# Will this change to a Trainium2 kernel pass its check?

The kernel runs 3 model parts in a row (gemma1b, dsv2, olmo1) on the 8 cores of one Trainium2 chip. It is written with Tile and Bass and kept as a source tree under src/, which a build step joins into one file. The check builds it, runs it in the instruction-level simulator with the race detector on, and compares the outputs with a reference. The source before the change passes.

## The change

~~~diff
--- a/src/common/stream.py
+++ b/src/common/stream.py
@@ -5,13 +5,19 @@
     def __init__(self, k, depth=16):
         self.k, self.depth, self.count = k, depth, 0
         self.ring = [k.tc.alloc_semaphore(f"stream{i}") for i in range(depth)]
-    def load(self, out, in_, after=(), run=None):
+        self.issued = []
+    def load(self, out, in_, after=(), run=None, ahead=None):
         sp = self.k.sp
         sp.wait(after)
         turn, slot = divmod(self.count, self.depth)
         self.count += 1
         if turn:
             sp.wait(Mark(self.ring[slot], 16 * turn))
+        if ahead:
+            sp.wait(self.issued[-ahead])
         sp.eng.dma_start(out=out, in_=in_, **({"max_dma_last_dim": run} if run else {})).then_inc(self.ring[slot], 16)
-        return Mark(self.ring[slot], 16 * (turn + 1))
+        self.issued.append(Mark(self.ring[slot], 16 * (turn + 1)))
+        return self.issued[-1]
+    def pieces(self, pairs, after=(), run=None, ahead=None):
+        return [self.load(out, in_, after, run, ahead) for out, in_ in pairs]
 
--- a/src/dsv2/inputs.py
+++ b/src/dsv2/inputs.py
@@ -12,13 +12,15 @@
     kv, raw = tiles(k.ins["dsv2_w_kv"], 0, 16), k.sb["d_wkv_raw"]
     k.m["d_wkv_raw"] = [k.stream.load(raw[:, :, 0:128], kv[:, :, bass.ds((k.sp_pid // 2) * 128, 128)], after),
                         k.stream.load(raw[:, :, 128:192], kv[:, :, 512:576])]
-def load_tiles(k, name, k0, k1, after=()):
+def load_tiles(k, name, k0, k1, after=(), ahead=None):
     out = {"w_q": "d_wq_raw", "w_lift": "d_lift", "w_o": "d_wo"}[name]
-    k.m.setdefault(("loaded", out), []).append(k.stream.load(k.sb[out][:, k0:k1, :], tiles(k.ins[f"dsv2_{name}"], k0, k1), after))
-def load_up(k, name, k0, after=()):
-    k1 = k0 + 4
-    out = k.sb[f"d_{name}"][:, FF * k0 : FF * k1].rearrange("p (k c) -> p k c", c=FF)
-    k.m.setdefault(f"d_{name}", []).append(k.stream.load(out, tiles(k.ins[f"dsv2_w_{name}"], k0, k1), after))
+    step = 4 if ahead else k1 - k0
+    pairs = [(k.sb[out][:, i : i + step, :], tiles(k.ins[f"dsv2_{name}"], i, i + step)) for i in range(k0, k1, step)]
+    k.m.setdefault(("loaded", out), []).append(k.stream.pieces(pairs, after, ahead=ahead))
+def load_up(k, name, after=(), ahead=None):
+    out = k.sb[f"d_{name}"][:, 0 : 16 * FF].rearrange("p (k c) -> p k c", c=FF)
+    src = tiles(k.ins[f"dsv2_w_{name}"], 0, 16)
+    k.m[f"d_{name}"] = k.stream.pieces([(out[:, i, :], src[:, i, :]) for i in range(16)], after, ahead=ahead)
 def pad(k, after):
     k.pool.wait(after)
     for name in ("d_gate", "d_up"):
@@ -27,9 +29,11 @@
     for rows in (slice(32, 64), slice(64, 128)):
         k.pool.wait(k.pool.last)
         k.m["d_down zeros"] = k.pool.done(k.nc.gpsimd.memset(k.sb["d_down"][rows, 5, :], 0.0))
-def load_down(k, hidden, after):
-    for j in hidden:
+def load_down(k, after, ahead=None):
+    pairs = []
+    for j in range(6):
         rows = 128 if j < 5 else HIDDEN[5][1]
-        src = k.ins["dsv2_w_down"][128 * j : 128 * j + rows, :]
-        k.m.setdefault("d_down", []).append(k.stream.load(k.sb["d_down"][0:rows, j, :], src, [after, k.m["folded"], k.m["d_down zeros"]], run=1024))
+        for cols in (slice(0, 1024), slice(1024, 2048)):
+            pairs.append((k.sb["d_down"][0:rows, j, cols], k.ins["dsv2_w_down"][128 * j : 128 * j + rows, cols]))
+    k.m["d_down"] = k.stream.pieces(pairs, [after, k.m["folded"], k.m["d_down zeros"]], run=1024, ahead=ahead)
 
--- a/src/phases/dsv2.py
+++ b/src/phases/dsv2.py
@@ -15,18 +15,11 @@
     lift.values(k, g, d)
     lift.scale_keys(k, g, 0, a)
     lift.scale_keys(k, g, 1, b)
-def stream_for_mlp(k, part):
-    if part == 0:
-        inputs.load_up(k, "gate", 0, [k.m["y", 0].ready, k.m["x1", 2], k.m["y_attn", 1]])
-        inputs.load_up(k, "gate", 4, k.m["y", 1].ready)
-        inputs.load_up(k, "gate", 8, k.m["yr", 1].ready)
-    elif part == 1:
-        inputs.load_tiles(k, "w_o", 0, 16, k.m["kvT", 0].ready)
-        for name, k0 in (("gate", 12), ("up", 0), ("up", 4), ("up", 8)):
-            inputs.load_up(k, name, k0)
-        inputs.load_up(k, "up", 12, k.m["d_mix", 0])
-    else:
-        inputs.load_down(k, range(6), k.m["xg", 0])
+def stream_for_mlp(k):
+    inputs.load_up(k, "gate", [k.m["x1", 2], k.m["y_attn", 1], k.m["w parts", 1].read], 3)
+    inputs.load_tiles(k, "w_o", 0, 16, ahead=2)
+    inputs.load_up(k, "up", ahead=3)
+    inputs.load_down(k, (), 2)
 def first_half(k):
     project.latents(k, 0, 4)
     late_end(k)
@@ -53,7 +46,6 @@
     attend.scores(k, 1, 0, 4)
     attend.scores(k, 1, 1, 5)
     out.send(k, 0, 2)
-    stream_for_mlp(k, 2)
     finish.spread_rows(k, 1)
     mlp.zero_rows(k)
     attend.softmax(k, 1, (4, 5))
@@ -66,8 +58,7 @@
     attend.mix(k, 1, 0, 0)
     attend.mix(k, 1, 1, 1)
 def dsv2_attention(k):
-    stream_for_mlp(k, 0)
+    stream_for_mlp(k)
     first_half(k)
-    stream_for_mlp(k, 1)
     second_half(k)
 
--- a/src/phases/mlp.py
+++ b/src/phases/mlp.py
@@ -1,4 +1,5 @@
 from src.common import act_tables
+from src.common.warm import warm
 from src.dsv2 import fold
 from src.dsv2 import inputs as d_inputs
 from src.gemma1b import attend, finish, inputs, mlp, out
@@ -45,10 +46,11 @@
         if n > 2:
             fold.fold_tile(k, "wq", n - 3)
     d_inputs.zero_down(k)
-    late(k, 0)
+    warm(k, 6, 6)
     finish.start(k, 0, 7)
     fold.fold_tile(k, "wq", 3)
     finish.end(k, 0, 4)
+    late(k, 0)
     late(k, 1)
     finish.send(k, 0, 5)
     fold.fold_tile(k, "wq", 4)
~~~

## Review

The change moves the dsv2 loads of gate, w_o, up and down into one stream_for_mlp call at the start of dsv2_attention and drops several waits. This search asks where the SBUF tiles d_gate, d_up, d_down, d_wo and the other raw names are placed or used across src/.

~~~text
$ grep -rnE 'd_gate|d_up|d_down|d_wo|d_wq_raw|d_lift|"loaded"' src
src/olmo1/inputs.py:14:def load_wo(k, after):
src/gemma1b/inputs.py:38:def load_up(k, name, part, k0, k1, after=()):
src/gemma1b/inputs.py:42:def load_down(k, k0, k1, after=()):
src/phases/last.py:43:    inputs.load_wo(k, k.m["d_mix", 1].read)
src/phases/mlp.py:7:    inputs.load_up(k, "w_up", 1, 0, 9, k.m["hT", 0])
src/phases/mlp.py:10:    inputs.load_down(k, 0, 3)
src/phases/mlp.py:11:    inputs.load_down(k, 3, 7)
src/phases/mlp.py:28:        9: [lambda: fold.fold_tile(k, "wkv", 4), lambda: fold.fold_lift(k, 0)],
src/phases/mlp.py:29:        10: [lambda: fold.fold_tile(k, "wkv", 5), lambda: fold.fold_lift(k, 1)],
src/phases/mlp.py:30:        11: [lambda: fold.fold_tile(k, "wkv", 6), lambda: fold.fold_lift(k, 2)],
src/phases/mlp.py:31:        12: [lambda: fold.fold_tile(k, "wkv", 7), lambda: fold.fold_lift(k, 3)],
src/phases/attention.py:26:        inputs.load_up(k, "w_gate", 0, k0, k0 + 3)
src/phases/attention.py:29:        inputs.load_up(k, "w_up", 0, k0, k0 + 3)
src/phases/attention.py:120:    inputs.load_up(k, "w_up", 0, 6, 9, k.m["w parts", 0].ready)
src/phases/attention.py:121:    inputs.load_up(k, "w_gate", 1, 0, 9)
src/phases/dsv2.py:20:        inputs.load_up(k, "gate", 0, [k.m["y", 0].ready, k.m["x1", 2], k.m["y_attn", 1]])
src/phases/dsv2.py:21:        inputs.load_up(k, "gate", 4, k.m["y", 1].ready)
src/phases/dsv2.py:22:        inputs.load_up(k, "gate", 8, k.m["yr", 1].ready)
src/phases/dsv2.py:26:            inputs.load_up(k, name, k0)
src/phases/dsv2.py:27:        inputs.load_up(k, "up", 12, k.m["d_mix", 0])
src/phases/dsv2.py:29:        inputs.load_down(k, range(6), k.m["xg", 0])
src/dsv2/inputs.py:16:    out = {"w_q": "d_wq_raw", "w_lift": "d_lift", "w_o": "d_wo"}[name]
src/dsv2/inputs.py:17:    k.m.setdefault(("loaded", out), []).append(k.stream.load(k.sb[out][:, k0:k1, :], tiles(k.ins[f"dsv2_{name}"], k0, k1), after))
src/dsv2/inputs.py:18:def load_up(k, name, k0, after=()):
src/dsv2/inputs.py:24:    for name in ("d_gate", "d_up"):
src/dsv2/inputs.py:29:        k.m["d_down zeros"] = k.pool.done(k.nc.gpsimd.memset(k.sb["d_down"][rows, 5, :], 0.0))
src/dsv2/inputs.py:30:def load_down(k, hidden, after):
src/dsv2/inputs.py:34:        k.m.setdefault("d_down", []).append(k.stream.load(k.sb["d_down"][0:rows, j, :], src, [after, k.m["folded"], k.m["d_down zeros"]], run=1024))
src/dsv2/mlp.py:17:    return [_product(k, g, j, w, bank) for w, bank in zip(("d_gate", "d_up"), banks)]
src/dsv2/mlp.py:40:    k.pe.wait(k.m["d_down"], k.m["d_hid", g], k.banks.free[bank])
src/dsv2/mlp.py:44:            t = mm(k, y[:, s, :], sb["d_down"][:, j, 128 * m : 128 * m + 128], sb[f"d_hid{g}"][:, j, :], j == 0, j == 5, mark=j == 5)
src/dsv2/plan.py:5:    row("C", 0, ("d_wq", [128, 9, 384], BF), ("d_wkv", [128, 9, 192], BF), ("d_lift", [128, 4, 512], BF), ("d_wo", [128, 16, 256], BF),
src/dsv2/plan.py:6:        ("d_down", [128, 6, 2048], BF))
src/dsv2/plan.py:7:    at = row("C", 24704, ("d_wq_raw", [128, 16, 384], BF), ("d_wkv_raw", [128, 16, 192], BF))
src/dsv2/plan.py:8:    assert at <= k.sb.at["d_down"] + 5 * 4096
src/dsv2/plan.py:9:    row("A", 0, ("d_gate", [128, 16 * FF + PAD], BF), ("d_up", [128, 16 * FF + PAD], BF))
src/dsv2/fold.py:12:    temp, ready = sb[room][:, 0:n], [k.m.get(f"d_{what}_raw"), k.m.get(("loaded", f"d_{what}_raw")), k.m["gains"]]
src/dsv2/fold.py:23:def fold_lift(k, j):
src/dsv2/fold.py:24:    k.act.wait(k.m["loaded", "d_lift"], k.m["gains"])
src/dsv2/fold.py:25:    k.m["d_lift"] = activate(k, k.sb["d_lift"][:, j, :], k.sb["d_lift"][:, j, :], ACT.Copy, scale=k.g["d_c"][:, j : j + 1])
(46 lines in all)
~~~

The search puts d_down, d_wo and d_wq_raw in row C and d_gate, d_up in row A (src/dsv2/plan.py lines 5 to 9). Hazards to settle: row A and C bytes still live, ("w parts", 1) read, ("loaded") nesting, late(k, 0) banks, ring depth. What do the mlp phases do, and in which order?

~~~text
$ cat -n src/phases/mlp.py | sed -n '1,75p'
1	from src.common import act_tables
2	from src.dsv2 import fold
3	from src.dsv2 import inputs as d_inputs
4	from src.gemma1b import attend, finish, inputs, mlp, out
5	UP = ((0, 2), (1, 3))
6	def stream_for_dsv2(k):
7	    inputs.load_up(k, "w_up", 1, 0, 9, k.m["hT", 0])
8	    d_inputs.load_kv(k)
9	    d_inputs.load_tiles(k, "w_lift", 0, 4)
10	    inputs.load_down(k, 0, 3)
11	    inputs.load_down(k, 3, 7)
12	    d_inputs.load_tiles(k, "w_q", 0, 16, [k.m["head scale", "q", 1], k.m["xo"]])
13	def gemma1b_down(k, g, banks=(0, 1, 2)):
14	    for c in range(3):
15	        mlp.down_part(k, g, c, banks[c], c == 1)
16	def beside_up(k, n):
17	    return {
18	        0: [lambda: attend.turn_probs(k, 1, 4), lambda: attend.mix(k, 1, 5)],
19	        1: [lambda: out.partial(k, 1, (6, 7, 5))],
20	        2: [lambda: fold.turn_tables(k, 4)],
21	        9: [lambda: out.late_residual(k, 0, 4, 5)],
22	        11: [lambda: out.late_residual(k, 1, 4, 5)],
23	        12: [lambda: out.late_residual(k, 2, 4, 5)],
24	        13: [lambda: out.late_residual(k, 3, 4, 5)],
25	    }.get(n, []) + {
26	        7: [lambda: fold.fold_tile(k, "wkv", 0), lambda: fold.fold_tile(k, "wkv", 1)],
27	        8: [lambda: fold.fold_tile(k, "wkv", 2), lambda: fold.fold_tile(k, "wkv", 3)],
28	        9: [lambda: fold.fold_tile(k, "wkv", 4), lambda: fold.fold_lift(k, 0)],
29	        10: [lambda: fold.fold_tile(k, "wkv", 5), lambda: fold.fold_lift(k, 1)],
30	        11: [lambda: fold.fold_tile(k, "wkv", 6), lambda: fold.fold_lift(k, 2)],
31	        12: [lambda: fold.fold_tile(k, "wkv", 7), lambda: fold.fold_lift(k, 3)],
32	        13: [lambda: fold.fold_tile(k, "wkv", 8)],
33	    }.get(n, [])
34	def late(k, j):
35	    mlp.late_tile(k, 2, j, UP[j % 2])
36	def gemma1b_mlp(k):
37	    for n, (g, j) in enumerate([(g, j) for js in (range(4), range(4, 7)) for g in (0, 1) for j in js]):
38	        mlp.up_tile(k, g, j, UP[j % 2])
39	        for step in beside_up(k, n):
40	            step()
41	    act_tables.use(k, "exp")
42	    d_inputs.pad(k, [k.m["x1", 2], k.m["y_attn", 1]])
43	    for n, bank in enumerate((4, 5, 6, 7, 4, 5)):
44	        mlp.down_part(k, n // 3, n % 3, bank, n % 3 == 1)
45	        if n > 2:
46	            fold.fold_tile(k, "wq", n - 3)
47	    d_inputs.zero_down(k)
48	    late(k, 0)
49	    finish.start(k, 0, 7)
50	    fold.fold_tile(k, "wq", 3)
51	    finish.end(k, 0, 4)
52	    late(k, 1)
53	    finish.send(k, 0, 5)
54	    fold.fold_tile(k, "wq", 4)
55	    late(k, 2)
56	    finish.start(k, 1, 6)
57	    fold.fold_tile(k, "wq", 5)
58	    finish.end(k, 1, 7)
59	    fold.fold_tile(k, "wq", 6)
60	    late(k, 3)
61	    finish.send(k, 1, 4)
62	    for j in (7, 8):
63	        fold.fold_tile(k, "wq", j)
64	def late_end(k):
65	    act_tables.use(k, "gelu")
66	    for j in (4, 5, 6):
67	        late(k, j)
68	    mlp.late_gelu(k, 2)
69	    act_tables.use(k, "exp")
~~~

This search asks where the marks named in the old and new waits of the loads are set and used: w parts, y_attn, x1, y ready, kvT, xg, folded.

~~~text
$ grep -rnE 'w parts|y_attn|"x1"|"yr"|\["y"|"kvT"|"xg"|"folded"|d_mix"|"loaded"' src
src/gemma1b/mlp.py:53:        k.m["y", g] = k.exchange.scatter(sb[f"y_dst{g}"][:], src[:], "R (S t) c -> S (R t) c", after=[k.m["y part", g, i] for i in range(3)])
src/gemma1b/mlp.py:56:    k.pe.wait(k.m["y", g], k.m["sum8"], k.banks.free[bank])
src/gemma1b/plan.py:23:    at = row("D", 32768, ("xo", [128, KT, OWN], BF), ("x1", [128, KT, OWN], F32), ("nsq", [128, KT, OWN], BF), ("yg", [128, KT, OWN], F32))
src/gemma1b/finish.py:17:    k.m["y0b", g] = tt(k.dve, y, yg, sb["x1"][:, :, own(g)], ALU.add)
src/gemma1b/finish.py:26:    k.m["yr", g] = k.exchange.gather(sb[f"yr{g}"].bitcast(I32)[:].rearrange("p r a b -> p r (a b)"), src.bitcast(I32)[:].rearrange("p a b -> p (a b)"),
src/gemma1b/finish.py:39:    k.pool.wait(k.m["yr", g], k.m["up done", 2], k.pool.last)
src/gemma1b/out.py:19:    k.m["w parts", a] = k.exchange.scatter(sb[f"w_dst{a}"][:], src[:], "R (S q) c -> S (R q) c", after=parts)
src/gemma1b/out.py:21:    k.pe.wait(k.m["w parts", a], k.m["heads16"], k.m["heads8"], k.banks.free[bank])
src/gemma1b/out.py:26:    k.m["y_attn", a] = t
src/gemma1b/out.py:48:    sq = [squares(k, y[:, i], k.m["y_attn", a], _natural(sb["nsq"][:, :, cols], count)[:, i]) for i in range(count)]
src/gemma1b/out.py:64:    b = k.m["x1", g] = tt(k.dve, sb["x1"][:, :, t], yg, sb["xo"][:, :, t], ALU.add)
src/gemma1b/out.py:66:    k.m["x1 gained", g] = tt(k.dve, yg, sb["x1"][:, :, t], over_tokens(k.g["g_m"], EACH), ALU.mult)
src/gemma1b/out.py:69:    k.m["x1 sq", g] = squares(k, k.sb["x1"][:, :, own(g)], k.m["x1", g], norm_room(k, g)[0])
src/phases/last.py:43:    inputs.load_wo(k, k.m["d_mix", 1].read)
src/phases/mlp.py:42:    d_inputs.pad(k, [k.m["x1", 2], k.m["y_attn", 1]])
src/phases/attention.py:120:    inputs.load_up(k, "w_up", 0, 6, 9, k.m["w parts", 0].ready)
src/phases/dsv2.py:20:        inputs.load_up(k, "gate", 0, [k.m["y", 0].ready, k.m["x1", 2], k.m["y_attn", 1]])
src/phases/dsv2.py:21:        inputs.load_up(k, "gate", 4, k.m["y", 1].ready)
src/phases/dsv2.py:22:        inputs.load_up(k, "gate", 8, k.m["yr", 1].ready)
src/phases/dsv2.py:24:        inputs.load_tiles(k, "w_o", 0, 16, k.m["kvT", 0].ready)
src/phases/dsv2.py:27:        inputs.load_up(k, "up", 12, k.m["d_mix", 0])
src/phases/dsv2.py:29:        inputs.load_down(k, range(6), k.m["xg", 0])
src/dsv2/inputs.py:17:    k.m.setdefault(("loaded", out), []).append(k.stream.load(k.sb[out][:, k0:k1, :], tiles(k.ins[f"dsv2_{name}"], k0, k1), after))
src/dsv2/inputs.py:34:        k.m.setdefault("d_down", []).append(k.stream.load(k.sb["d_down"][0:rows, j, :], src, [after, k.m["folded"], k.m["d_down zeros"]], run=1024))
src/dsv2/mlp.py:6:    k.pe.wait(k.m["d_pad"], k.m[w], k.m["xg", g], k.banks.free[bank])
src/dsv2/mlp.py:54:        k.m["d_y", g, 0] = k.m["d_y", g, 1] = k.exchange.scatter(dst[:], src[:], "R p S i t -> S p R i t", after=[*parts, k.m["d_mix", 1]])
src/dsv2/project.py:11:    k.pe.wait(k.m["yr", g], k.m["d_wkv"], k.banks.free[bank])
src/dsv2/project.py:16:    k.dve.wait(t, k.m["yr", g])
src/dsv2/project.py:19:    k.m["kvT", g] = k.exchange.gather(sb[f"kvT{g}"][:].rearrange("p (r t) -> p r t", r=8), sb[f"kv_src{g}"][:], "R p t -> S p R t", after=[e])
src/dsv2/project.py:26:    k.pe.wait(k.m["yr", g], k.m["d_wq"], k.banks.free[bank])
src/dsv2/project.py:30:    k.dve.wait(t, k.m["yr", g])
src/dsv2/fold.py:12:    temp, ready = sb[room][:, 0:n], [k.m.get(f"d_{what}_raw"), k.m.get(("loaded", f"d_{what}_raw")), k.m["gains"]]
src/dsv2/fold.py:15:        k.act.wait(ready, k.m.get(("folded", room)))
src/dsv2/fold.py:22:    k.m["folded"] = k.m["folded", room] = k.m[f"d_{what}"] = a
src/dsv2/fold.py:24:    k.act.wait(k.m["loaded", "d_lift"], k.m["gains"])
src/dsv2/fold.py:44:    k.m["folded", "fold"] = t
src/dsv2/lift.py:11:        lane.wait(k.m["kvT", g])
src/dsv2/lift.py:15:    k.pe.wait(k.m["kvT", g], k.m["d_lift"], k.banks.free[bank])
src/dsv2/lift.py:33:    k.pe.wait(k.m["kvT", g], k.m["d_lift"], k.banks.free[bank])
src/dsv2/attend.py:13:    k.act.wait(k.m["y", 2].read if g else None)
(45 lines in all)
~~~

This read asks what the whole stream file says about the ring, the wait and the tiles helper.

~~~text
$ cat -n src/common/stream.py | sed -n '1,30p'
1	from src.common.lanes import Mark
2	def tiles(dram, k0, k1, p=128):
3	    return dram[p * k0 : p * k1, :].rearrange("(k p) c -> p k c", p=p)
4	class Stream:
5	    def __init__(self, k, depth=16):
6	        self.k, self.depth, self.count = k, depth, 0
7	        self.ring = [k.tc.alloc_semaphore(f"stream{i}") for i in range(depth)]
8	    def load(self, out, in_, after=(), run=None):
9	        sp = self.k.sp
10	        sp.wait(after)
11	        turn, slot = divmod(self.count, self.depth)
12	        self.count += 1
13	        if turn:
14	            sp.wait(Mark(self.ring[slot], 16 * turn))
15	        sp.eng.dma_start(out=out, in_=in_, **({"max_dma_last_dim": run} if run else {})).then_inc(self.ring[slot], 16)
16	        return Mark(self.ring[slot], 16 * (turn + 1))
~~~

The ring reuses a semaphore after its former value is met; Mark comes from src/common/lanes.py. How do wait and flat treat values and nesting?

~~~text
$ cat -n src/common/lanes.py | sed -n '1,40p'
1	class Mark:
2	    def __init__(self, sem, value):
3	        self.sem, self.value = sem, value
4	class Lane:
5	    def __init__(self, tc, eng, name):
6	        self.eng, self.name = eng, name
7	        self.sem = tc.alloc_semaphore(f"lane_{name}")
8	        self.count, self.seen = 0, {}
9	    def done(self, inst):
10	        inst.then_inc(self.sem, 1)
11	        self.count += 1
12	        self.last = Mark(self.sem, self.count)
13	        return self.last
14	    def wait(self, *marks):
15	        want = {}
16	        for m in flat(marks):
17	            if m.value > max(want.get(id(m.sem), (0,))[0], self.seen.get(id(m.sem), 0)):
18	                want[id(m.sem)] = (m.value, m.sem)
19	        for key, (value, sem) in want.items():
20	            self.eng.wait_ge(sem, value)
21	            self.seen[key] = value
22	def flat(marks):
23	    for m in marks:
24	        if m is None:
25	            continue
26	        if isinstance(m, (list, tuple)):
27	            yield from flat(m)
28	        else:
29	            yield m
~~~

The placement of every row A and C tile decides the overwrite hazards. This read asks where src/gemma1b/plan.py places the tiles of rows A, B, C and D.

~~~text
$ cat -n src/gemma1b/plan.py | sed -n '1,55p'
1	from src.common.kit import BF, F32
2	from src.gemma1b.config import EACH, FF, GROUPS, KT, OWN, PAD
3	BLOCK = 8704
4	def place(k):
5	    row = k.sb.row
6	    row("A", 0, ("x_tok", [128, 3, 1152], BF), ("xT", [128, 9, 384], BF), ("w_k", [128, 9, 256], BF), ("w_v", [128, 9, 256], BF),
7	        ("w_q", [128, 9, 256], BF), ("w_o", [128, 2, 1152], BF),
8	        *((f"w_{way}{a}", [128 - 64 * a, 1152], BF) for way in ("src", "dst") for a in (0, 1)))
9	    row("B", 0, ("w_gate", [128, KT * FF + PAD], BF), ("w_up", [128, KT * FF + PAD], BF), ("w_down", [128, 7, 1152], BF))
10	    row("B", 24576, *((f"y0_side{g}", [128, KT, 128], BF) for g in (0, 1)))
11	    row("D", 43712, ("y0_rows0", [128, 1152], BF))
12	    row("D", 58560, ("y0_rows1", [128, 768], BF))
13	    row("D", 59840, ("pairs", [128, 64], BF), ("pairs8", [64, 32], BF))
14	    k.sb.tiny("y0_rows2", [128, 384], BF)
15	    row("C", 22656, ("junk", [128, 3, 1152], BF), ("x48", [48, 1152], BF))
16	    at = row("D", 0, ("mask", [128, 2, 384], BF), ("cos", [128, 3, 128], BF), ("sin", [128, 3, 128], BF), ("head_gains", [1, 512], BF),
17	             ("ck", [128, 3, 256], F32), ("sk", [128, 3, 256], F32), ("cq", [128, 2, 256], F32), ("sq", [128, 2, 256], F32),
18	             ("kT", [128, 2, 384], BF), ("qT", [128, 2, 192], BF), ("v", [128, 3, 256], BF), ("t1", [128, 2, 256], F32),
19	             ("t2", [128, 2, 256], F32), ("kr", [128, 3, 256], BF), ("prob", [128, 2, 384], F32), ("probn", [128, 2, 384], BF),
20	             ("probT", [128, 3, 192], BF))
21	    at = row("D", at, ("mixT", [128, 2, 192], BF), ("cos_q", [128, 2, 128], BF), ("sin_q", [128, 2, 128], BF))
22	    assert at <= 32768
23	    at = row("D", 32768, ("xo", [128, KT, OWN], BF), ("x1", [128, KT, OWN], F32), ("nsq", [128, KT, OWN], BF), ("yg", [128, KT, OWN], F32))
24	    for g in range(GROUPS):
25	        at = row("D", at, (f"h_src{g}", [128, KT, EACH], BF), (f"yr_src{g}", [128, KT + 2, EACH], BF))
26	    at = row("D", at, ("y0_tok", [16, 1152], BF))
27	    assert at <= 43712
28	    for g in range(GROUPS):
29	        row("D", BLOCK * g + 4096, (f"y_src{g}", [128, 1152], BF), (f"y_dst{g}", [128, 1152], BF))
30	    row("D", BLOCK * 2, ("hT2", [128, 8, KT, EACH], BF), ("hid2", [128, 7, 128], BF), ("gate2", [128, 7, 128], BF))
31	    at = row("D", 43712, *((f"hT{g}", [128, 8, KT, EACH], BF) for g in (0, 1)), *((f"hid{g}", [128, 7, 128], BF) for g in (0, 1)),
32	             ("act1", [128, 2, 128], BF))
33	    assert at <= 58304
~~~

This read asks what src/gemma1b/out.py reads from w_dst and w parts, and when y_attn and x1 are marked.

~~~text
$ cat -n src/gemma1b/out.py | sed -n '1,75p'
1	from src.common.kit import ALU, F32
2	from src.common.norms import over_tiles, over_tokens, pooled_end, pooled_start, squares, token_scale
3	from src.common.ops import act_copy, copy, mm, tt
4	from src.gemma1b.attend import ROWS
5	from src.gemma1b.config import D, EACH, KT, OWN
6	def partial(k, a, banks):
7	    sb, n, src = k.sb, ROWS[a], k.sb[f"w_src{a}"]
8	    k.pe.wait(k.m["mixT", a], k.m["w_o"])
9	    parts = []
10	    for c, bank in enumerate(banks):
11	        k.pe.wait(k.banks.free[bank])
12	        cols, y = slice(384 * c, 384 * c + 384), k.banks.acc(bank, n, 384)
13	        for half in (0, 1):
14	            t = mm(k, y, sb["mixT"][:, half, 128 * a : 128 * a + n], sb["w_o"][:, half, cols], half == 0, half == 1, mark=half == 1)
15	        lane = k.act if c == 1 else k.dve
16	        lane.wait(t)
17	        e = k.banks.free[bank] = act_copy(k, src[:, cols], y) if c == 1 else copy(k.dve, src[:, cols], y)
18	        parts.append(e)
19	    k.m["w parts", a] = k.exchange.scatter(sb[f"w_dst{a}"][:], src[:], "R (S q) c -> S (R q) c", after=parts)
20	def over_heads(k, a, bank):
21	    k.pe.wait(k.m["w parts", a], k.m["heads16"], k.m["heads8"], k.banks.free[bank])
22	    n = ROWS[a] // 8
23	    out = k.banks.acc(bank, 128, 2 * KT * n).rearrange("p (r k t) -> p k r t", r=2, k=KT)
24	    for m in range(KT):
25	        t = mm(k, out[:, m], k.sb[f"w_dst{a}"][:, 128 * m : 128 * m + 128], k.sb["heads8" if a else "heads16"][:], True, True, mark=m == KT - 1)
26	    k.m["y_attn", a] = t
27	def own(g):
28	    return slice(EACH * g, EACH * g + EACH)
29	def norm_room(k, g):
30	    return k.sb["nsq"][:, :, own(g)], k.sb["yg"][:, :, own(g)]
31	def norm_start(k, g, y, ready, gain):
32	    sq, yg = norm_room(k, g)
33	    a = k.m["norm sq", g] = squares(k, y, ready, sq)
34	    k.dve.wait(a, k.m["gains"])
35	    k.m["norm gained", g] = tt(k.dve, yg, y, over_tokens(gain, EACH), ALU.mult)
36	    return k.m["norm gained", g]
37	def norm_end(k, g, bank):
38	    (sq, yg), scale = norm_room(k, g), k.sb["n_scale"][:, own(g)]
39	    c = token_scale(k, sq, k.m["norm sq", g], scale, D, bank)
40	    k.dve.wait(k.m["norm gained", g], c)
41	    return tt(k.dve, yg, yg, over_tiles(scale, KT), ALU.mult)
42	def _natural(x, count):
43	    return x.rearrange("p k (g t r) -> p g k t r", g=count, r=2)
44	def _gain_first(k, a, y_bank):
45	    sb, first, count = k.sb, 2 * a, 2 - a
46	    cols = slice(EACH * first, EACH * (first + count))
47	    y = k.banks.acc(y_bank, 128, 2 * KT * 8 * count).rearrange("p (r k g t) -> p g k t r", r=2, k=KT, g=count)
48	    sq = [squares(k, y[:, i], k.m["y_attn", a], _natural(sb["nsq"][:, :, cols], count)[:, i]) for i in range(count)]
49	    gain = k.g["g_a2"].unsqueeze(2).unsqueeze(3).to_broadcast([128, KT, EACH // 2, 2])
50	    k.dve.wait(sq, k.m["gains"])
51	    for i in range(count):
52	        out = _natural(sb["yg"][:, :, cols], count)[:, i]
53	        k.m["norm gained", first + i] = k.banks.free[y_bank] = tt(k.dve, out, y[:, i], gain, ALU.mult)
54	    return sq, cols
55	def first_norm(k, y_bank, bank):
56	    sq, cols = _gain_first(k, 0, y_bank)
57	    scale = k.sb.tiny("n_scale", [128, OWN], F32)[:, cols]
58	    k.m["scale1"] = token_scale(k, k.sb["nsq"][:, :, cols], sq, scale, D, bank)
59	def second_start(k, g, scale=None, ready=None):
60	    sb, t, (_, yg) = k.sb, own(g), norm_room(k, g)
61	    k.dve.wait(k.m["norm gained", g], ready or k.m["scale1"])
62	    a = tt(k.dve, yg, yg, over_tiles(sb["n_scale"][:, t] if scale is None else scale, KT), ALU.mult)
63	    k.dve.wait(a, k.m["xo"])
64	    b = k.m["x1", g] = tt(k.dve, sb["x1"][:, :, t], yg, sb["xo"][:, :, t], ALU.add)
65	    k.dve.wait(b)
66	    k.m["x1 gained", g] = tt(k.dve, yg, sb["x1"][:, :, t], over_tokens(k.g["g_m"], EACH), ALU.mult)
67	    return a
68	def second_squares(k, g):
69	    k.m["x1 sq", g] = squares(k, k.sb["x1"][:, :, own(g)], k.m["x1", g], norm_room(k, g)[0])
70	def _h(k, g, scale, ready):
71	    k.dve.wait(k.m["x1 gained", g], ready)
72	    k.m["h", g] = tt(k.dve, k.sb[f"h_src{g}"][:], norm_room(k, g)[1], over_tiles(scale, KT), ALU.mult)
73	    return k.m["h", g]
74	def send(k, g, after=()):
75	    k.m["hT", g] = k.exchange.gather(k.sb[f"hT{g}"][:], k.sb[f"h_src{g}"][:], "R p k t -> S p R k t", after=[k.m["h", g], *after])
~~~

Marks are plain semaphore thresholds, nesting is flattened, and d_up overlies gemma1b w_src and w_dst in zone A. This search asks where the exchange defines scatter and gather and what read and ready mean.

~~~text
$ grep -rnE '\.read\b|\.ready\b|def (scatter|gather)|class Exchange|read =|ready =' src
src/gemma1b/finish.py:8:    y, ready = total(k, g, bank)
src/gemma1b/finish.py:23:    ready = [k.m["y0 sq", g], k.m["twos"]]
src/gemma1b/finish.py:53:    k.m["y0 read"] = k.m["rows", "y0_2"].read
src/gemma1b/qkv.py:40:    ew, ew_ready = (sb["x_ew"], k.m["ew", i]) if what == "k" else (sb["q_ew"], k.m["q ew", i])
src/phases/last.py:15:        ready = mlp.up_products(k, g, 0, UP[0])
src/phases/last.py:43:    inputs.load_wo(k, k.m["d_mix", 1].read)
src/phases/attention.py:120:    inputs.load_up(k, "w_up", 0, 6, 9, k.m["w parts", 0].ready)
src/phases/dsv2.py:20:        inputs.load_up(k, "gate", 0, [k.m["y", 0].ready, k.m["x1", 2], k.m["y_attn", 1]])
src/phases/dsv2.py:21:        inputs.load_up(k, "gate", 4, k.m["y", 1].ready)
src/phases/dsv2.py:22:        inputs.load_up(k, "gate", 8, k.m["yr", 1].ready)
src/phases/dsv2.py:24:        inputs.load_tiles(k, "w_o", 0, 16, k.m["kvT", 0].ready)
src/common/exchange.py:4:class Exchange:
src/common/exchange.py:7:        self.all_read = []
src/common/exchange.py:12:        arrived, read = self.k.tc.alloc_semaphore(f"arrived{n}"), self.k.tc.alloc_semaphore(f"read{n}")
src/common/exchange.py:15:        mark.read = Mark(read, pool.eng.remote_dma_broadcast_local_sem_inc)
src/common/exchange.py:16:        mark.ready = after
src/common/exchange.py:17:        self.all_read.append(mark.read)
src/common/exchange.py:25:    def gather(self, out, in_, word=None, after=()):
src/common/exchange.py:27:    def scatter(self, out, in_, word, after=()):
src/dsv2/fold.py:12:    temp, ready = sb[room][:, 0:n], [k.m.get(f"d_{what}_raw"), k.m.get(("loaded", f"d_{what}_raw")), k.m["gains"]]
src/dsv2/attend.py:13:    k.act.wait(k.m["y", 2].read if g else None)
src/dsv2/attend.py:29:    k.act.wait(t, k.m["d_mix", 0].read if g else None)
~~~

This read asks which engine folds the raw weights, and what fold_tile and turn_tables read or write, since the down loads now start much sooner.

~~~text
$ cat -n src/dsv2/fold.py | sed -n '1,50p'
1	from src.common.kit import ACT, ALU, BF
2	from src.common.ops import activate, copy, stt, ts, turn
3	def _pairs(out, src, temp):
4	    if out.shape[1] == 192:
5	        return [(out, src, temp)]
6	    by_head = lambda a: a.rearrange("p (h c) -> p h c", h=2)
7	    return [(by_head(out[:, 0:256]), by_head(src)[:, :, 0:128], by_head(temp)[:, :, 0:128]),
8	            (by_head(out[:, 256:384]), by_head(src)[:, :, 128:192], by_head(temp)[:, :, 128:192])]
9	def fold_tile(k, what, j):
10	    sb, dve, g, room = k.sb, k.dve, k.g["d_a"], ("fold", "fold2")[j % 2]
11	    dest, raw, n = sb[f"d_{what}"], sb[f"d_{what}_raw"], {"wkv": 192, "wq": 384}[what]
12	    temp, ready = sb[room][:, 0:n], [k.m.get(f"d_{what}_raw"), k.m.get(("loaded", f"d_{what}_raw")), k.m["gains"]]
13	    dve.wait(ready)
14	    if j < 7:
15	        k.act.wait(ready, k.m.get(("folded", room)))
16	        dve.wait(activate(k, temp, raw[:, j + 9, :], ACT.Copy, scale=g[:, j + 9 : j + 10]))
17	    for out, src, t in _pairs(dest[:, j, :], raw[:, j, :], temp):
18	        if j < 7:
19	            a = stt(dve, out, src, g[:, j : j + 1], t, ALU.mult, ALU.add)
20	        else:
21	            a = ts(dve, out, src, g[:, j : j + 1], ALU.mult)
22	    k.m["folded"] = k.m["folded", room] = k.m[f"d_{what}"] = a
23	def fold_lift(k, j):
24	    k.act.wait(k.m["loaded", "d_lift"], k.m["gains"])
25	    k.m["d_lift"] = activate(k, k.sb["d_lift"][:, j, :], k.sb["d_lift"][:, j, :], ACT.Copy, scale=k.g["d_c"][:, j : j + 1])
26	def _wide(k):
27	    return k.sb["fold"][:].bitcast(BF)[:, 0:512].rearrange("p (a b c d) -> p a b c d", a=2, b=2, c=4)
28	def spread_tables(k):
29	    k.pool.wait(k.m["dsv2_small"])
30	    for at, name in enumerate(("cos", "sin")):
31	        for i in (0, 1):
32	            k.m["wide"] = copy(k.pool, _wide(k)[:, at, i], k.sb[f"d_{name}"][:, i, :].unsqueeze(1).to_broadcast([128, 4, 32]))
33	def turn_tables(k, bank):
34	    wide = _wide(k)
35	    k.pe.wait(k.m["wide"], k.banks.free[bank])
36	    for at in (0, 1):
37	        for i in (0, 1):
38	            src = wide[:, at, i].rearrange("p a b -> p (a b)")
39	            t = turn(k, k.banks.turn(bank, 128, 128, 256 * at + 128 * i), src, k.c["ident"], mark=i == 1)
40	    k.act.wait(t)
41	    from_psum = lambda name, at: k.act.done(k.nc.scalar.copy(k.sb[name][:], k.banks.turn(bank, 128, 256, at)))
42	    from_psum("d_cosT", 0)
43	    k.m["d_tables"] = k.banks.free[bank] = from_psum("d_sinT", 256)
44	    k.m["folded", "fold"] = t
~~~

This read asks which waits and banks finish.start, end and send use, and whether late(k, 0) is waited for there.

~~~text
$ cat -n src/gemma1b/finish.py | sed -n '1,75p'
1	from src.common.kit import ALU, F32, I32
2	from src.common.norms import squares, token_scale
3	from src.common.ops import act_copy, copy, tt, turn
4	from src.gemma1b.config import EACH, KT
5	from src.gemma1b.mlp import total
6	from src.gemma1b.out import norm_end, norm_room, norm_start, own
7	def start(k, g, bank):
8	    y, ready = total(k, g, bank)
9	    k.banks.free[bank] = norm_start(k, g, y, ready, k.g["g_m2"])
10	def y0_of(k, g):
11	    return k.sb[f"yr_src{g}"][:, 0:9, :]
12	def end(k, g, bank):
13	    sb, y = k.sb, y0_of(k, g)
14	    a = norm_end(k, g, bank)
15	    k.dve.wait(a)
16	    sq, yg = norm_room(k, g)
17	    k.m["y0b", g] = tt(k.dve, y, yg, sb["x1"][:, :, own(g)], ALU.add)
18	    if g < 2:
19	        k.m["y0 sq", g] = squares(k, y, k.m["y0b", g], sq)
20	def send(k, g, bank):
21	    sb, src = k.sb, k.sb[f"yr_src{g}"]
22	    ones = [sb["twos"][:] if kt < 7 else sb["ones"][:] for kt in range(KT)]
23	    ready = [k.m["y0 sq", g], k.m["twos"]]
24	    scale = src.bitcast(F32)[:].rearrange("p a b -> p (a b)")[:, 72:88]
25	    a = token_scale(k, norm_room(k, g)[0], ready, scale, 2048, bank, ones)
26	    k.m["yr", g] = k.exchange.gather(sb[f"yr{g}"].bitcast(I32)[:].rearrange("p r a b -> p r (a b)"), src.bitcast(I32)[:].rearrange("p a b -> p (a b)"),
27	                                      "R p f -> S p R f", after=[a, k.m["y0b", g]])
28	def _turn(k, n, src, outs, banks):
29	    done = []
30	    for b, k0, k1, out in ((banks[0], 0, 6, outs[0]), (banks[1], 6, 9, outs[1])):
31	        k.pe.wait(k.banks.free[b])
32	        for kt in range(k0, k1):
33	            t = turn(k, k.banks.turn(b, n, 128, 128 * (kt - k0)), src[:, kt, :], k.c["ident"], mark=kt == k1 - 1)
34	        k.act.wait(t)
35	        e = k.banks.free[b] = act_copy(k, out, k.banks.turn(b, n, 128 * (k1 - k0)))
36	        done.append(e)
37	    return done
38	def spread_rows(k, g):
39	    k.pool.wait(k.m["yr", g], k.m["up done", 2], k.pool.last)
40	    out = k.sb[f"y0_side{g}"][:].rearrange("p k (r t) -> p r k t", r=8)
41	    k.m["y0 side", g] = copy(k.pool, out, k.sb[f"yr{g}"][:, :, 0:9, :])
42	def turn_all_rows(k, g, banks):
43	    sb = k.sb
44	    k.pe.wait(k.m["y0 side", g])
45	    k.act.wait(k.m["x2", 0])
46	    outs = (sb["y0_rows1"][:], sb["y0_rows2"][:]) if g else (sb["y0_rows0"][:, 0:768], sb["y0_rows0"][:, 768:1152])
47	    k.m["rows", f"y0_{g}"] = _turn(k, 128, sb[f"y0_side{g}"], outs, banks)
48	def turn_rows(k, g, banks):
49	    sb = k.sb
50	    k.pe.wait(k.m["y0b", g])
51	    done = _turn(k, EACH, y0_of(k, g), (sb["y0_tok"][:, 0:768], sb["y0_tok"][:, 768:1152]), banks)
52	    k.m["rows", "y0_2"] = k.exchange.gather(k.rows["y0_2"][:, :, :], sb["y0_tok"][:], after=done)
53	    k.m["y0 read"] = k.m["rows", "y0_2"].read
~~~

The fold lines close the raw-weight question: folded follows the last raw read. Open: later SP loads may have leaned on the dropped waits (xg 0, d_mix 0, kvT 0). What does src/phases/last.py issue?

~~~text
$ cat -n src/phases/last.py | sed -n '1,80p'
1	from src.common import act_tables
2	from src.common.warm import warm
3	from src.dsv2 import mlp, out, rows
4	from src.gemma1b import finish
5	from src.olmo1 import attend, inputs, project
6	from src.olmo1 import out as o_out
7	from src.phases.keys import turn_keys
8	from src.phases.mlp import UP
9	def dsv2_mlp_and_olmo1(k):
10	    up = lambda g, j: mlp.up_tile(k, g, j, UP[j % 2])
11	    def down(g, *quads, banks=(0, 1, 2, 3)):
12	        for n in quads:
13	            mlp.down(k, g, n // 2, n % 2, banks[n], n % 2 == 1)
14	    def first_tile(g, bank):
15	        ready = mlp.up_products(k, g, 0, UP[0])
16	        out.end_scales(k, g, bank)
17	        mlp.up_scale(k, g, 0, UP[0], ready)
18	    act_tables.use(k, "silu")
19	    out.start_scales(k, 0)
20	    first_tile(0, 5)
21	    for n in range(3):
22	        inputs.load_keys(k, n, k.m["up done", 2])
23	    for j in range(1, 5):
24	        up(0, j)
25	    out.w_o(k, 1, 4)
26	    out.residual(k, 1, 4)
27	    up(0, 5)
28	    out.send(k, 1, 5)
29	    for i in range(3):
30	        inputs.load_projection(k, i, [k.m["rows", "y0_0"], k.m["rows", "y0_1"], k.m["down 1", 2]])
31	    for part in (0, 1):
32	        inputs.load_values(k, part, [k.m["query", 1, 1], k.m["kn", 1, 1], k.m["d_v", 1]])
33	    for part in (2, 3):
34	        inputs.load_values(k, part, k.m["d_out", 1])
35	    mlp.silu(k, 0)
36	    mlp.product(k, 0)
37	    project.prepare(k)
38	    finish.turn_rows(k, 2, (6, 7))
39	    turn_keys(k, (4, 5), 0, 1, on_act=True)
40	    down(0, 0, 1, 2, 3, banks=(6, 7, 4, 5))
41	    for part in (4, 5):
42	        inputs.load_values(k, part, k.m["y0 read"])
43	    inputs.load_wo(k, k.m["d_mix", 1].read)
44	    turn_keys(k, (4, 5), 2, 3)
45	    out.start_scales(k, 1)
46	    turn_keys(k, (7, 4), 4, 5, on_act=True)
47	    first_tile(1, 6)
48	    up(1, 1), up(1, 2)
49	    turn_keys(k, (5,), 6)
50	    mlp.finish(k, 0, 7)
51	    project.send(k)
52	    up(1, 3)
53	    turn_keys(k, (4, 5), 7)
54	    up(1, 4), up(1, 5)
55	    mlp.silu(k, 1)
56	    turn_keys(k, (4, 5), 8, 9)
57	    mlp.product(k, 1)
58	    act_tables.use(k, "exp")
59	    turn_keys(k, (6, 7), 10, 11)
60	    rows.rows(k, 0, 5)
61	    project.center(k, 4)
62	    down(1, 0)
63	    project.project(k, 5)
64	    project.token_scales(k, 4)
65	    down(1, 1)
66	    project.rotate(k, 4, 5)
67	    down(1, 2)
68	    for name in ("y0_0", "y0_1", "y0_2"):
69	        k.finished.output(k.sp, name)
70	    attend.scores(k, 0, 96, 4)
71	    attend.turn_scores(k, 4, 5, 6)
72	    attend.softmax(k, 5, 6)
73	    down(1, 3)
74	    attend.turn_probs(k, 5, 6)
75	    attend.mix(k, 0, 4)
76	    attend.mix(k, 1, 4)
77	    mlp.finish(k, 1, 6, (0,))
78	    rows.rows(k, 1, 5, (0,))
79	    warm(k, 3, 4)
80	    o_out.w_o(k, 4)
~~~

The later loads carry waits of their own: up done 2, d_out 1, y0 read, d_mix 1 read. Open: whether any other tile lies in zone A or C, notably in bytes 14464 to 22656 of C (d_wo). Which lines place tiles in those zones?

~~~text
$ grep -rnE '"[AC]"|put\(' src
src/olmo1/plan.py:5:    at = row("C", 0, ("o_v0", [128, 64, 128], BF), ("o_c", [128, 16, 48], BF), ("o_sq", [128, 16, 48], BF), ("o_mix", [128, 8, 2, 48], BF))
src/olmo1/plan.py:7:    row("A", 44160, ("y1T", [128, 8, 2, 48], BF))
src/gemma1b/plan.py:6:    row("A", 0, ("x_tok", [128, 3, 1152], BF), ("xT", [128, 9, 384], BF), ("w_k", [128, 9, 256], BF), ("w_v", [128, 9, 256], BF),
src/gemma1b/plan.py:15:    row("C", 22656, ("junk", [128, 3, 1152], BF), ("x48", [48, 1152], BF))
src/phases/last.py:69:        k.finished.output(k.sp, name)
src/schedule.py:10:        k.finished.output(k.act, name)
src/common/finished.py:6:    def output(self, lane, name):
src/common/arena.py:3:ZONES = {"CONST": (0, 8192), "A": (8192, 46080), "B": (54272, 49152), "C": (103424, 47232), "D": (150656, 62176)}
src/common/arena.py:12:    def put(self, name, shape, dtype, zone, at):
src/common/arena.py:27:        return self.put(name, shape, dtype, "CONST", at)
src/common/arena.py:33:            self.put(name, shape, dtype, zone, at)
src/dsv2/plan.py:5:    row("C", 0, ("d_wq", [128, 9, 384], BF), ("d_wkv", [128, 9, 192], BF), ("d_lift", [128, 4, 512], BF), ("d_wo", [128, 16, 256], BF),
src/dsv2/plan.py:7:    at = row("C", 24704, ("d_wq_raw", [128, 16, 384], BF), ("d_wkv_raw", [128, 16, 192], BF))
src/dsv2/plan.py:9:    row("A", 0, ("d_gate", [128, 16 * FF + PAD], BF), ("d_up", [128, 16 * FF + PAD], BF))
~~~

Beyond the tiles seen before, the search shows olmo1's y1T at 44160 of zone A and its o_v0, o_c, o_sq and o_mix from 0 of zone C. Open: a simulator rule for narrower row pieces, and last.py line 32 marks whose producers were not read. Do the traced waits hold in the check?

## Verdict

1. The change issues gate, w_o, up and down loads before first_half, in smaller pieces, drops throttling waits and moves late(k, 0).
2. Zone A: d_up overlies w_src and w_dst. y_attn 1 follows the PE reads of w_dst; w_src1 is covered by ("w parts", 1).read. For w_src0, stream_for_dsv2 line 7 already made SP wait for hT 0, which other cores send after receiving w parts 0.
3. Zone C: d_wo (14464 to 22656) has no earlier tenant. d_down starts at 22656; raw weights end at 24704 + 12288 + 6144 = 43136, below slot 5. SP still waits for folded, set on DVE after the last raw read, and for d_down zeros.
4. Ring: sp.wait on 16 * turn stays, so one DMA at a time increments a slot. ahead waits for earlier DMAs of the same queue, hence no cycle. flat accepts the nested lists.
5. PSUM: late tiles use banks 0 to 3, and the finish.start and finish.end of group 0, which late(k, 0) now follows, use 7 and 4.
6. Heaviest risk: olmo1 loads inherited SP's old waits for xg 0 and d_mix 0. Keys wait for up done 2, projections for y0 rows and down 1, values 2 and 3 for d_out 1, values 4 and 5 for y0 read, which follows the PE wait for xg 0. Values 0 and 1 wait for query, kn and d_v; those producers were not read, likely sound. The kernel likely passes.

Forecast: passes.

## The check

~~~text
tile_stack_gemma1b_dsv2_olmo1.py: 47 modules, 1888 lines
Relative error of output 0 in the simulator: 5.175e-03
Relative error of output 1 in the simulator: 6.809e-03
Relative error of output 2 in the simulator: 7.753e-03
1 passed
~~~

## What the pass rests on

The check passed with relative errors up to 7.753e-03, so the forecast of a pass held; the row pieces met no simulator rule. The last.py line 32 producers stay unread. The down loads now start before first_half and no longer wait for xg 0. Does the folded wait alone order them after the reads of d_wq_raw?

The folded mark in load_down orders the d_down writes (zone C from 22656) after the DVE folds that read d_wq_raw (24704 to 36992). The other waits on SP, x1 2, y_attn 1, the read of w parts 1, earlier loads and d_down zeros, do not follow the late wq folds: zero_down is issued on Pool after the copies of down_part, while folds 2 to 8 are issued later than those copies on DVE. Without folded, a down load and a fold read of the same bytes have no order, so the race detector should report RaceCondition.

~~~diff
--- a/src/dsv2/inputs.py
+++ b/src/dsv2/inputs.py
@@ -35,5 +35,5 @@
         rows = 128 if j < 5 else HIDDEN[5][1]
         for cols in (slice(0, 1024), slice(1024, 2048)):
             pairs.append((k.sb["d_down"][0:rows, j, cols], k.ins["dsv2_w_down"][128 * j : 128 * j + rows, cols]))
-    k.m["d_down"] = k.stream.pieces(pairs, [after, k.m["folded"], k.m["d_down zeros"]], run=1024, ahead=ahead)
+    k.m["d_down"] = k.stream.pieces(pairs, [after, k.m["d_down zeros"]], run=1024, ahead=ahead)
 
~~~

The build succeeds and the run stops with RaceCondition between a DMA write of d_down issued on SP and a read of d_wq_raw by a fold on DVE or ACT, in bytes 24704 to 36992 of zone C.

~~~text
tile_stack_gemma1b_dsv2_olmo1.py: 47 modules, 1888 lines
E   concourse.bass_interp.WorkerRaceCondition: Worker process crashed during simulation: 1 (exit code 1), 2 (exit code 1), 3 (exit code 1), 4 (exit code 1), 5 (exit code 1), 6 (exit code 1), 7 (exit code 1), 8 (exit code 1)
E   Worker 1 raised bass_rust.RaceCondition: Single-core race (core 0)
E   WRITE(timed_kernel/d_down_165) without proper synchronization with prior op READ(timed_kernel/d_wq_raw_166) which is DVE instruction #113, but this WRITE is only synchronized with DVE instructions through #112. The current op is SDMA packets on HWDGE queue of SP (qSPDynamicHW) engines 0,1,2,3,4,5,6,7,8,9,10,11,12,13,14,15 (#58 on engine 0).
E   Prior Instruction I-1451 : DVE TensorScalarPtr wait:S[lane_act]>=88 out=[dt.bfloat16@timed_kernel/d_wq_161_set+768:[[3456, 128], [1, 256]]] in=[dt.bfloat16@timed_kernel/d_wq_raw_166_set+768:[[6144, 128], [192, 2], [1, 128]], dt.float32@timed_kernel/gains_717_set+29:[[67, 128], [1, 1]], dt.float32@timed_kernel/fold_188_set:[[384, 128], [192, 2], [1, 128]]] op0=AluOpType.mult reverse0=False op1=AluOpType.add reverse1=False apply_transpose=False is_tensor_scalar_addr=False is_scalar_tensor_tensor=True is_tensor_tensor_scan=False negate_second_output=False  update:S[lane_dve]++1 layer=timed_kernel
E   Current Instruction I-1777 :  SP DMACopy wait:S[stream8]>=64 out=[dt.bfloat16@timed_kernel/d_down_165_set+1024:[[12288, 128], [512, 2], [1, 512]]] in=[dt.bfloat16@dsv2_w_down_set+1024:[[2048, 128], [512, 2], [1, 512]]] queue=qSPDynamicHW mode=Copy oob_is_err=True cce_op=AluOpType.bypass single_packet=False ant_dge_precooked=True  update:S[stream10]+=16 layer=timed_kernel
E   Prior READ AP: PhysicalAccessPattern(ap=[[6144, 128], [192, 2], [1, 128]], offset=768, dtype=dt.bfloat16, dynamic_ap_info=None, memref='timed_kernel/d_wq_raw_166', memsetref='timed_kernel/d_wq_raw_166_set', shape_register=None, bass_ap=None)
E   Current WRITE AP: PhysicalAccessPattern(ap=[[12288, 128], [512, 2], [1, 512]], offset=1024, dtype=dt.bfloat16, dynamic_ap_info=None, memref='timed_kernel/d_down_165', memsetref='timed_kernel/d_down_165_set', shape_register=None, bass_ap=None)
E   Shadow view of prior READ:917
E   Shadow view of current WRITE:945
E   Prior Instruction Traceback:
E     File "test_sim_stack_gemma1b_dsv2_olmo1.py", line 1161, in test_tile_stack_gemma1b_dsv2_olmo1
E       _rtest()
E     File "test_sim_stack_gemma1b_dsv2_olmo1.py", line 867, in test_tile_stack_gemma1b_dsv2_olmo1
E       _ret = tile_stack_gemma1b_dsv2_olmo1_kernel(tc, ins, outs)
E     File "src/main.py:26, in tile_stack_gemma1b_dsv2_olmo1_kernel
E       schedule__run(k)
E     File "src/schedule.py:5, in schedule__run
E       phases_mlp__gemma1b_mlp(k)
E     File "src/phases/mlp.py:47, in phases_mlp__gemma1b_mlp
E       dsv2_fold__fold_tile(k, "wq", n - 3)
E     File "src/dsv2/fold.py:19, in dsv2_fold__fold_tile
E       a = common_ops__stt(dve, out, src, g[:, j : j + 1], t, common_kit__ALU.mult, common_kit__ALU.add)
E     File "src/common/ops.py:20, in common_ops__stt
E       return lane.done(lane.eng.scalar_tensor_tensor(out=out, in0=a, scalar=s, in1=b, op0=op0, op1=op1))
E   Current Instruction Traceback:
E     File "test_sim_stack_gemma1b_dsv2_olmo1.py", line 1161, in test_tile_stack_gemma1b_dsv2_olmo1
E       _rtest()
E     File "test_sim_stack_gemma1b_dsv2_olmo1.py", line 867, in test_tile_stack_gemma1b_dsv2_olmo1
E       _ret = tile_stack_gemma1b_dsv2_olmo1_kernel(tc, ins, outs)
E     File "src/main.py:26, in tile_stack_gemma1b_dsv2_olmo1_kernel
E       schedule__run(k)
E     File "src/schedule.py:6, in schedule__run
E       phases_dsv2__dsv2_attention(k)
E     File "src/phases/dsv2.py:61, in phases_dsv2__dsv2_attention
E       phases_dsv2__stream_for_mlp(k)
E     File "src/phases/dsv2.py:22, in phases_dsv2__stream_for_mlp
E       dsv2_inputs__load_down(k, (), 2)
E     File "src/dsv2/inputs.py:38, in dsv2_inputs__load_down
E       k.m["d_down"] = k.stream.pieces(pairs, [after, k.m["d_down zeros"]], run=1024, ahead=ahead)
E     File "src/common/stream.py:22, in pieces
...
E     File "src/common/stream.py:18, in load
E       sp.eng.dma_start(out=out, in_=in_, **({"max_dma_last_dim": run} if run else {})).then_inc(self.ring[slot], 16)
E   caused by RuntimeError: in instruction I-1777: OpDebugInfo(OpDebugInfoData { op_name: None, tensorizer_id: None, filename: Some("tile_stack_gemma1b_dsv2_olmo1.py"), lineno: Some(153), bass_funcname: Some("common_stream__Stream.load"), kernel_name: Some("test_tile_stack_gemma1b_dsv2_olmo1:timed_kernel"), 
E   (The other workers' errors are in this exception's `raised`, and on stderr.)
1 failed
~~~

## Why

In src/dsv2/inputs.py, load_down still makes SP wait for k.m["folded"], which fold_tile in src/dsv2/fold.py sets on DVE and which stands at the last wq fold when load_down is called. Its pieces write d_down, whose bytes in zone C overlap d_wq_raw. With the wait the check passed. With only that wait removed, the run ended in RaceCondition: an SP DMA write of d_down (offset 1024) against a DVE read of d_wq_raw (offset 768, wq fold 2). The runs do not isolate the ring waits, the zone A waits, the place of late(k, 0) or the waits of the olmo1 loads.

With the folded wait, the d_down loads passed both when issued after first_half and when issued before it; without it, the loads issued before first_half raced with a fold's read.

Read before the verdict: src/phases/mlp.py:1-75, src/common/stream.py:1-30, src/common/lanes.py:1-40, src/gemma1b/plan.py:1-55, src/gemma1b/out.py:1-75, src/dsv2/fold.py:1-50, src/gemma1b/finish.py:1-75, src/phases/last.py:1-80.
